# Will this change to a Trainium2 kernel pass its check?

The kernel runs 3 model parts in a row (vith, stable3, phimoe) on the 8 cores of one Trainium2 chip. It is written with Tile and Bass and kept as a source tree under src/, which a build step joins into one file. The check builds it, runs it in the instruction-level simulator with the race detector on, and compares the outputs with a reference. The source before the change passes.

## The change

~~~diff
--- a/src/common/consts.py
+++ b/src/common/consts.py
@@ -11,9 +11,6 @@
         nc.vector.memset(self.filler[:], 0.0)
         self.ones = pool.tile([P, P], BF16, name="ones")
         nc.gpsimd.memset(self.ones[:], 1.0)
-        self.row0 = pool.tile([P, P], BF16, name="row0")
-        nc.gpsimd.memset(self.row0[:], 0.0)
-        nc.gpsimd.memset(self.row0[0:1, :], 1.0)
         self.power = pool.tile([P, 1], F32, name="power")
         nc.gpsimd.memset(self.power[:], -0.5)
         self.mask_q = self._mask(cx, "mask_q", -1, 1)
--- a/src/common/exchange.py
+++ b/src/common/exchange.py
@@ -1,4 +1,4 @@
-from src.common.base import EVERYONE
+from src.common.base import EVERYONE, ROWS
 class Round:
     def __init__(self, cx, bufs, name):
         self.bufs = bufs
@@ -6,13 +6,17 @@
         self.block = cx.tc.collective(replica_groups=EVERYONE, shared_outs=outs, sems=len(outs), stream=name)
         self.cc = self.block.__enter__()
         self.sems = dict(zip(bufs, self.cc.sems))
-    def push(self, name, in_, out=None, **form):
-        inc = self.cc.remote_dma_broadcast_einops(self.bufs[name] if out is None else out, in_, remote_sem=self.sems[name], **form)
+    def _push(self, name, moves, form, pattern, sizes):
+        inc = 0
+        for out, in_ in moves:
+            inc += self.cc.remote_dma_broadcast_einops(out, in_, remote_sem=self.sems[name], sizes=sizes, **{form: pattern})
         self.cc.wait_inc(self.sems[name], inc, acquire=[self.bufs[name]])
-    def gather(self, name, in_, pattern, out=None, **sizes):
-        self.push(name, in_, out, repeat=pattern, sizes=sizes)
-    def deal(self, name, part, blocks, width):
-        self.push(name, part, rearrange="R (S j) (u c) -> S (u j) R c", sizes=dict(u=blocks, c=width))
+    def gather(self, name, moves, pattern, **sizes):
+        self._push(name, moves, "repeat", pattern, sizes)
+    def deal(self, name, part, rows, width):
+        buf = self.bufs[name]
+        moves = [(buf[b * rows : (b + 1) * rows], part[:, :, b * width : (b + 1) * width]) for b in range(buf.shape[0] // rows)]
+        self._push(name, moves, "rearrange", "R (S j) t c -> S (t j) R c", dict(c=width, t=rows // ROWS))
     def close(self):
         self.block.__exit__(None, None, None)
 
--- a/src/common/rows.py
+++ b/src/common/rows.py
@@ -1,28 +1,24 @@
-from src.common.base import ALU, BF16, F32, P, ROWS, spans
+from src.common.base import ALU, BF16, F32, P, spans
 class Blocks:
-    def __init__(self, cx, blocks, name):
+    def __init__(self, cx, blocks, rows, name):
         nc = cx.nc
-        self.n, tiles = blocks, P // (blocks * ROWS)
-        n = tiles * ROWS
-        e = cx.keep.tile([n, tiles, blocks, ROWS], BF16, name=f"{name}_e")
-        src = cx.c.ident[:n, :n].rearrange("p (t j) -> p t j", j=ROWS)
+        self.n, self.rows, self.all = blocks, rows, blocks * rows
+        e = cx.work.tile([rows, blocks, rows], BF16, name=f"{name}_e", tag="setup_e", bufs=1)
         for b in range(blocks):
-            nc.vector.tensor_copy(out=e[:, :, b, :], in_=src)
+            nc.vector.tensor_copy(out=e[:, b, :], in_=cx.c.ident[:rows, :rows])
         ps = cx.ps_m.tile([P, 512], F32, name="mm", tag="mm")
-        flat = e[:].rearrange("p t b j -> p (t b j)")
-        nc.tensor.matmul(ps[:, :P], flat, flat, start=True, stop=True)
-        self.avg = cx.keep.tile([P, P], F32, name=f"{name}_avg")
-        nc.vector.tensor_scalar(out=self.avg[:], in0=ps[:, :P], scalar1=1.0 / blocks, scalar2=None, op0=ALU.mult)
-        sel = cx.keep.tile([blocks, tiles, blocks, ROWS], BF16, name=f"{name}_sel")
-        one = cx.c.ident[:blocks, :blocks].unsqueeze(2).to_broadcast([blocks, blocks, ROWS])
-        for t in range(tiles):
-            nc.vector.tensor_copy(out=sel[:, t, :, :], in_=one)
-        self.sel = sel[:].rearrange("b t c j -> b (t c j)")
+        flat = e[:].rearrange("p b r -> p (b r)")
+        nc.tensor.matmul(ps[: self.all, : self.all], flat, flat, start=True, stop=True)
+        self.avg = cx.keep.tile([self.all, self.all], F32, name=f"{name}_avg")
+        nc.vector.tensor_scalar(out=self.avg[:], in0=ps[: self.all, : self.all], scalar1=1.0 / blocks, scalar2=None, op0=ALU.mult)
+        sel = cx.keep.tile([blocks, blocks, rows], BF16, name=f"{name}_sel")
+        nc.vector.tensor_copy(out=sel[:], in_=cx.c.ident[:blocks, :blocks].unsqueeze(2).to_broadcast([blocks, blocks, rows]))
+        self.sel = sel[:].rearrange("b c r -> b (c r)")
     def spread(self, cx, vec, out, width):
         for a, b in spans(width):
             ps = cx.ps_t.tile([P, 512], F32, name="tp", tag="tp")
-            cx.nc.tensor.matmul(ps[:, : b - a], self.sel, vec[:, a:b], start=True, stop=True)
-            cx.nc.scalar.copy(out=out[:, a:b], in_=ps[:, : b - a])
+            cx.nc.tensor.matmul(ps[: self.all, : b - a], self.sel, vec[:, a:b], start=True, stop=True)
+            cx.nc.scalar.copy(out=out[: self.all, a:b], in_=ps[: self.all, : b - a])
 def summed(cx, ps, got, rows, a, b, extra, moved=()):
     nc = cx.nc
     terms = [(m, x, c, d) for m, x, c, d in moved]
@@ -31,8 +27,8 @@
         terms.append((one[:rows, :rows], t, 0, b - a))
     for i, (m, x, c, d) in enumerate(terms):
         nc.tensor.matmul(ps[:rows, c:d], m, x, start=i == 0, stop=i == len(terms) - 1)
-def row_stats(cx, pieces, rows, blocks, eps, name):
-    nc, pool = cx.nc, cx.work
+def row_stats(cx, pieces, blocks, eps, name):
+    nc, pool, rows = cx.nc, cx.work, blocks.all
     st = pool.tile([P, 4, 6], F32, name=f"{name}_st", tag="ln_st")
     for i, x in enumerate(pieces):
         nc.vector.bn_stats(out=st[:rows, i, :], in_=x)
@@ -41,7 +37,7 @@
     nc.vector.scalar_tensor_tensor(out=mv[:rows, 1:2], in0=mv[:rows, 0:1], scalar=mv[:rows, 0:1], in1=mv[:rows, 1:2], op0=ALU.mult, op1=ALU.add)
     yield
     ps = cx.ps_t.tile([P, 512], F32, name="tp", tag="tp")
-    nc.tensor.matmul(ps[:rows, :2], blocks.avg[:rows, :rows], mv[:rows, :], start=True, stop=True)
+    nc.tensor.matmul(ps[:rows, :2], blocks.avg[:], mv[:rows, :], start=True, stop=True)
     all_ = pool.tile([P, 2], F32, name=f"{name}_all", tag="ln_all")
     nc.vector.tensor_scalar(out=all_[:rows, :], in0=ps[:rows, :2], scalar1=0.0, scalar2=None, op0=ALU.add)
     rs = pool.tile([P, 1], F32, name=f"{name}_rs", tag="ln_rs", bufs=3)
@@ -60,36 +56,30 @@
         at = c.stop
     nc.vector.scalar_tensor_tensor(out=h[:rows, :width], in0=t[:rows, :width], scalar=rs[:rows, 0:1], in1=bias[:rows, :width], op0=ALU.mult, op1=ALU.add)
     return h
-def turned(cx, h, rows, blocks, width, out):
-    nc = cx.nc
-    nb = width // P
-    tiles = rows // (blocks * ROWS)
+def turned(cx, h, blocks, width, out):
+    nc, nb, n = cx.nc, width // P, blocks.rows
     ps = cx.ps_t.tile([P, 8, P], BF16, name="tp", tag="tp")
     for i in range(nb):
-        nc.tensor.transpose(out=ps[:, i, :rows], in_=h[:rows, i * P : (i + 1) * P], identity=cx.c.ident[:rows, :rows])
-    for b in range(blocks):
-        src = ps[:, :nb, :rows].rearrange("p i (t b j) -> p b i t j", t=tiles, b=blocks)[:, b]
-        dst = out[:, b * nb : (b + 1) * nb, :].rearrange("p i (t j) -> p i t j", t=tiles)
-        (nc.vector.tensor_copy if b % 2 else nc.scalar.copy)(out=dst, in_=src)
+        nc.tensor.transpose(out=ps[:, i, : blocks.all], in_=h[: blocks.all, i * P : (i + 1) * P], identity=cx.c.ident[: blocks.all, : blocks.all])
+    for b in range(blocks.n):
+        (nc.vector.tensor_copy if b % 2 else nc.scalar.copy)(out=out[:, b * nb : (b + 1) * nb, :], in_=ps[:, :nb, b * n : (b + 1) * n])
 class Picks:
-    def __init__(self, cx, pairs, few, many, name):
-        nc = cx.nc
-        tiles = P // (many * ROWS)
-        n = tiles * ROWS
-        src = cx.c.ident[:n, :n].rearrange("p (t j) -> p t j", j=ROWS)
+    def __init__(self, cx, pairs, few, pitch, many, name):
+        nc, n = cx.nc, P // many
+        src = cx.c.ident[:n, :n]
         side = []
-        for blocks in (few, many):
-            e = cx.work.tile([n, blocks, tiles, blocks, ROWS], BF16, name=f"{name}_{blocks}", tag=f"{name}_{blocks}", bufs=1)
-            nc.gpsimd.memset(e[:], 0.0)
+        for blocks, step in ((few, pitch), (many, n)):
+            e = cx.work.tile([n, blocks, blocks, step], BF16, name=f"{name}_{blocks}", tag=f"setup_{blocks}", bufs=1)
+            nc.vector.memset(e[:], 0.0)
             for b in range(blocks):
-                nc.gpsimd.tensor_copy(out=e[:, b, :, b, :], in_=src)
+                nc.vector.tensor_copy(out=e[:, b, b, :n], in_=src)
             side.append(e)
-        self.rows = tiles * few * ROWS
+        self.rows = few * pitch
         self.m = cx.arena.tile(name)
         self.at = {p: i for i, p in enumerate(pairs)}
         for p, i in self.at.items():
             ps = cx.ps_t.tile([P, 512], F32, name="tp", tag="tp")
-            l, r = (side[x][:, p[x]].rearrange("p t b j -> p (t b j)") for x in range(2))
+            l, r = (side[x][:, p[x]].rearrange("p b r -> p (b r)") for x in range(2))
             nc.tensor.matmul(ps[: self.rows, :P], l, r, start=True, stop=True)
             nc.vector.tensor_copy(out=self.m[: self.rows, i, :], in_=ps[: self.rows, :P])
     def __getitem__(self, pair):
--- a/src/main.py
+++ b/src/main.py
@@ -1,6 +1,6 @@
 from src.common.base import ALL_AXES
 from src.schedule import Program
-ROWS_SPLIT = ("vith_w_o", "vith_w_down", "stable3_w_o")
+ROWS_SPLIT = ("vith_w_down", "stable3_w_o")
 COLS_SPLIT = ("vith_w_q", "vith_w_k", "vith_w_v", "vith_w_up", "stable3_w_q", "stable3_w_k", "stable3_w_v", "phimoe_gates")
 VECS_SPLIT = ("vith_b_q", "vith_b_k", "vith_b_v", "vith_b_up")
 EXPERTS_SPLIT = ("phimoe_w_gate", "phimoe_w_up", "phimoe_w_down")
--- a/src/memory.py
+++ b/src/memory.py
@@ -9,11 +9,12 @@
     "v_wqkv": ((P, 3, 10, 160), BF16, 0, 0),
     "v_bias": ((P, 3, 160), BF16, 0, 0),
     "s_bias": ((P, 3, 320), BF16, 2, 11),
+    "s_b32": ((P, 20, 32), BF16, 2, 3),
     "mixT0": ((P, 3, P), BF16, 0, 13),
     "mixT1": ((P, 3, P), BF16, 0, 13),
     "v_qkT": ((P, 4, 768), BF16, 0, 1),
     "v_v": ((P, 6, 2, 81), BF16, 0, 1),
-    "v_wo": ((P, 2, 1280), BF16, 0, 1),
+    "v_wo": ((P, 10, 1280), BF16, 0, 4),
     "v_up": ((P, 10, 640), BF16, 0, 7),
     "v_down": ((P, 5, 1280), BF16, 0, 7),
     "s_w": ((P, 3, 10, 320), BF16, 1, 11),
@@ -21,7 +22,8 @@
     "s_wo": ((P, 3, 2560), BF16, 5, 13),
     "s_qkT": ((P, 8, 512), BF16, 7, 13),
     "s_v": ((P, 4, 4, 81), BF16, 7, 13),
-    "s_pick": ((64, 8, P), BF16, 0, 15),
+    "s_pickA": ((64, 8, P), BF16, 0, 13),
+    "s_pickB": ((P, 8, P), BF16, 0, 15),
     "p_g_m": ((P, 512), BF16, 8, 13),
     "p_b_m": ((P, 512), BF16, 8, 13),
     "p_gspread": ((P, 3, 2, P), BF16, 8, 15),
@@ -36,13 +38,13 @@
 for g, n, own, rows, mlp, end, deal, over in (("A", 2, 64, 2, 4, 4, 4, 6), ("B", 4, 128, 4, 5, 7, 7, 9)):
     PLAN |= {
         f"v_own{g}": ((own, 640), BF16, 0, rows),
-        f"v_part{g}": ((P, n, 1280), BF16, 1, rows),
-        f"v_goto{g}": ((own, 8, 640), BF16, 0, rows),
+        f"v_mix{g}": ((P, n, 2, 80), BF16, 1, rows),
+        f"v_goto{g}": ((own // 2, 8, 160), BF16, 0, rows),
         f"v_x1{g}": ((own, 640), F32, rows, over),
         f"v_h{g}": ((P, 10, n * 16), BF16, rows, mlp),
         f"v_hT{g}": ((P, 8, 10, n * 16), BF16, 0, end),
         f"v_hid{g}": ((P, 5, n, P), BF16, mlp, end),
-        f"v_part2{g}": ((P, n, 1280), BF16, mlp, end + 1),
+        f"v_part{g}": ((P, n, 1280), BF16, mlp, end + 1),
         f"v_gotm{g}": ((own, 8, 640), BF16, 0 if g == "A" else 5, over),
         f"v_y{g}": ((own, 640), BF16, over, END),
     }
--- a/src/phimoe/rows.py
+++ b/src/phimoe/rows.py
@@ -2,7 +2,7 @@
 from src.common.base import F32, P
 from src.phimoe import config as C
 def norm(cx, y1, acc, t, avg):
-    for stats in rows.row_stats(cx, [acc], P, avg, C.EPS, "p_m"):
+    for stats in rows.row_stats(cx, [acc], avg, C.EPS, "p_m"):
         if not stats:
             yield
     yield rows.scaled(cx, [y1[:]], *stats, P, t["g_m"], t["b_m"], C.BLOCK, "p_m")
--- a/src/schedule.py
+++ b/src/schedule.py
@@ -19,7 +19,7 @@
         self.A = cx.arena = Arena(cx, PLAN, LIMIT)
         self.stream = Stream(cx)
         self.x1, self.y0 = {}, {}
-        self.y1, self.part, self.buf, self.round = {}, {}, {}, None
+        self.y1, self.buf, self.round = {}, {}, None
     def start(self):
         cx, A = self.cx, self.A
         xs = [A.tile(f"v_x{t}") for t in range(V.TILES)]
@@ -29,8 +29,10 @@
         cx.pid_rows = bass.ds(cx.nc.sync.partition_id() * ROWS, ROWS)
         self.own = {g: v_weights.own_rows(cx, g) for g in V.GROUPS}
         self.vh = Heads(cx, "v", V.HEADS, V.TILES, V.SCALE, False)
-        self.avg2, self.avg4 = Blocks(cx, 2, "avg2"), Blocks(cx, 4, "avg4")
-        self.picks = Picks(cx, list(dict.fromkeys((p[0], p[1]) for p in S.PIECES + S.TAILS)), 2, 4, "s_pick")
+        self.blocks = {g: Blocks(cx, V.BLOCKS, n, f"v_{g}") for g, n in V.ROWS_OF.items()}
+        self.blocks4 = Blocks(cx, S.BLOCKS, P // S.BLOCKS, "s")
+        pairs = list(dict.fromkeys((p[0], p[1]) for p in S.PIECES + S.TAILS))
+        self.picks = {g: Picks(cx, pairs, V.BLOCKS, n, S.BLOCKS, f"s_pick{g}") for g, n in V.ROWS_OF.items()}
         self.turn = Turned(cx)
         self.open("v_gotoA", "v_gotoB", "v_hTA", "v_hTB", "v_gotmA")
         warm(cx, 24)
@@ -42,32 +44,33 @@
         for n in names:
             self.buf[n] = self.cx.dram(f"{n}_all", [CORES, *OUT[n]], BF16) if n in OUT else self.A.tile(n)
         self.round = Round(self.cx, {n: self.buf[n][tuple(slice(None) for _ in self.buf[n].shape)] for n in names}, names[0])
-    def deal_vith(self, name, g):
-        self.round.deal(f"v_got{name}{g}", self.part[g][:].rearrange("p t c -> p (t c)"), 2 * len(V.GROUPS[g]), V.BLOCK)
     def vith_attention(self):
         cx = self.cx
-        self.part = {g: self.A.tile(f"v_part{g}") for g in V.GROUPS}
-        return v_attention.steps(cx, self.vh, self.turn, self.vt["wo"], self.part, lambda g: self.deal_vith("o", g))
+        mix = {g: self.A.tile(f"v_mix{g}") for g in V.GROUPS}
+        def deal(g):
+            self.round.deal(f"v_goto{g}", mix[g][:].rearrange("p t h e -> p t (h e)"), V.ROWS_OF[g], V.COLS)
+        return v_attention.steps(cx, self.vh, mix, deal)
     def vith_rows(self, g):
         cx = self.cx
-        for out in v_rows.attention_out(cx, g, self.buf[f"v_goto{g}"], self.own[g], self.vt, self.avg2):
+        for out in v_rows.attention_out(cx, g, self.buf[f"v_goto{g}"], self.own[g], self.vt, self.blocks[g]):
             yield
         self.x1[g], h = out
         mine = self.A.tile(f"v_h{g}")
-        turned(cx, h, V.ROWS_OF[g], V.BLOCKS, V.BLOCK, mine)
-        self.round.gather(f"v_hT{g}", mine[:], "R p k n -> S p R k n")
+        turned(cx, h, self.blocks[g], V.BLOCK, mine)
+        self.round.gather(f"v_hT{g}", [(self.buf[f"v_hT{g}"][:], mine[:])], "R p k n -> S p R k n")
         yield
     def vith_mlp(self, g):
-        self.part[g] = self.A.tile(f"v_part2{g}")
-        yield from v_mlp.steps(self.cx, g, self.buf[f"v_hT{g}"], self.vt, self.part[g])
-        self.deal_vith("m", g)
+        part = self.A.tile(f"v_part{g}")
+        yield from v_mlp.steps(self.cx, g, self.buf[f"v_hT{g}"], self.vt, part)
+        self.round.deal(f"v_gotm{g}", part[:], V.ROWS_OF[g], V.BLOCK)
     def hand_over(self, g):
         cx = self.cx
-        self.y0[g], pieces = v_rows.layer_out(cx, g, self.buf[f"v_gotm{g}"], self.x1[g], self.vt, self.avg2)
-        for x in s_rows.norm(cx, self.y0[g], pieces, 64, self.avg2):
+        self.y0[g], pieces = v_rows.layer_out(cx, g, self.buf[f"v_gotm{g}"], self.x1[g], self.vt, self.blocks[g])
+        for x in s_rows.norm(cx, self.y0[g], pieces, self.blocks[g]):
             yield
-        out = self.buf[f"s_x{g}"][:].rearrange("p t (b c) -> p (t b) c", b=2)
-        self.round.gather(f"s_x{g}", x[:64, :], "R (u j) c -> S (R j) u c", out, j=ROWS)
+        buf, n = self.buf[f"s_x{g}"], V.ROWS_OF[g]
+        moves = [(buf[:, :, b * V.BLOCK : (b + 1) * V.BLOCK], x[b * n : b * n + 32, :]) for b in range(V.BLOCKS)]
+        self.round.gather(f"s_x{g}", moves, "R (t j) c -> S (R j) t c", t=2)
         yield
     def stable3_qkv(self, g):
         return s_qkv.steps(self.cx, self.sh, g, self.buf[f"s_x{g}"], self.st, self.st["bias"])
@@ -75,41 +78,42 @@
         cx, A = self.cx, self.A
         part, tail = A.tile(f"s_part{g}"), A.tile(f"s_tail{g}")
         yield from s_attention.steps(cx, self.sh, self.turn, g, self.st["wo"], part, tail)
-        self.round.deal(f"s_got{g}", part[:].rearrange("p t c -> p (t c)"), 8, S.NB)
-        self.round.deal(f"s_gott{g}", tail[:].rearrange("p t c -> p (t c)"), 8, S.LB)
+        self.round.deal(f"s_got{g}", part[:], 32, S.NB)
+        self.round.deal(f"s_gott{g}", tail[:], 32, S.LB)
     def stable3_out(self, g):
-        self.y1[g] = s_rows.layer_out(self.cx, g, self.buf[f"s_got{g}"], self.buf[f"s_gott{g}"], self.y0[g], self.picks)
+        self.y1[g] = s_rows.layer_out(self.cx, g, self.buf[f"s_got{g}"], self.buf[f"s_gott{g}"], self.y0[g], self.picks[g])
         yield
     def experts_norm(self):
         cx = self.cx
         yield from self.stable3_out("A")
         y, _, acc = self.y1["A"]
-        for h in p_rows.norm(cx, y, acc, self.pt, self.avg4):
+        for h in p_rows.norm(cx, y, acc, self.pt, self.blocks4):
             yield
         mine = self.A.tile("p_h")
-        turned(cx, h, P, M.BLOCKS, M.BLOCK, mine)
-        self.round.gather("p_hT", mine[:], "R p k n -> S p R k n")
+        turned(cx, h, self.blocks4, M.BLOCK, mine)
+        self.round.gather("p_hT", [(self.buf["p_hT"][:], mine[:])], "R p k n -> S p R k n")
         yield
     def experts(self):
         cx, A = self.cx, self.A
         hid, part = A.tile("p_hid"), A.tile("p_part")
         yield from experts.hidden(cx, self.buf["p_hT"], self.pt, self.gates, hid)
         yield from experts.down(cx, hid, self.pt, part)
-        self.round.deal("p_got", part[:].rearrange("p t c -> p (t c)"), 8, M.BLOCK)
+        self.round.deal("p_got", part[:], 32, M.BLOCK)
         self.y2 = p_rows.layer_out(cx, self.buf["p_got"], self.y1["A"][0])
-    def send(self, rows, n, out, tiles, blocks, width, first, name):
-        cx = self.cx
-        all_ = self.buf[name]
-        self.round.gather(name, rows[:n, :], "R n c -> S R n c")
+    def send(self, rows, n, out, tiles, width, first, name):
+        cx, all_ = self.cx, self.buf[name]
+        self.round.gather(name, [(all_[:, :, :], rows[:])], "R n c -> S R n c")
         o = cx.outs[out].rearrange("(t r j) c -> t r j c", r=CORES, j=ROWS)
-        for i, t in enumerate(tiles):
-            for b in range(blocks):
-                at = (i * blocks + b) * ROWS
+        for b in range(all_.shape[1] // n):
+            for i, t in enumerate(tiles):
+                at = b * n + i * ROWS
                 cx.nc.sync.dma_start(out=o[t, :, :, first + b * width : first + (b + 1) * width], in_=all_[:, at : at + ROWS, :])
+    def send_vith(self, g):
+        self.send(self.y0[g], V.ROWS_OF[g], 0, V.GROUPS[g], V.BLOCK, 0, f"y0{g}")
     def send_stable3(self, g):
         y, z, _ = self.y1[g]
-        self.send(y, P, 1, S.GROUPS[g], 4, S.NB, 0, f"y1{g}")
-        self.send(z, P, 1, S.GROUPS[g], 4, S.LB, S.NEXT, f"z1{g}")
+        self.send(y, 32, 1, S.GROUPS[g], S.NB, 0, f"y1{g}")
+        self.send(z, 32, 1, S.GROUPS[g], S.LB, S.NEXT, f"z1{g}")
     def second_layer(self):
         self.sh = Heads(self.cx, "s", S.HEADS, S.TILES, S.SCALE, True)
     def third_layer(self):
@@ -117,7 +121,7 @@
         self.pt, loads = p_weights.loads(cx)
         self.stream.load(loads + p_weights.expert_loads(cx, self.pt, 0))
     def spread_third(self):
-        p_weights.spread_vectors(self.cx, self.pt, self.avg4)
+        p_weights.spread_vectors(self.cx, self.pt, self.blocks4)
         self.gates = p_weights.spread_gates(self.cx, self.pt["gates"])
     def run(self):
         cx = self.cx
@@ -129,7 +133,7 @@
         self.start()
         self.st, loads = s_weights.loads(cx)
         load(loads)
-        v_weights.spread_vectors(cx, self.vt, self.avg2)
+        v_weights.spread_vectors(cx, self.vt, self.blocks["B"])
         weave(self.vith_attention())
         bias = s_weights.bias_row(cx, self.st)
         weave(bias, {-1: [self.vith_rows("A")]})
@@ -147,9 +151,9 @@
         run(qkv)
         weave(self.stable3_attention("B"), {2: [self.experts_norm()]})
         load(p_weights.down_loads(cx, self.pt))
-        weave(self.experts(), {1: [lambda: self.send(self.y0["A"], 64, 0, V.GROUPS["A"], 2, V.BLOCK, 0, "y0A")],
-            2: [self.stable3_out("B")], 3: [lambda: self.send(self.y0["B"], 128, 0, V.GROUPS["B"], 2, V.BLOCK, 0, "y0B")],
+        weave(self.experts(), {1: [lambda: self.send_vith("A")],
+            2: [self.stable3_out("B")], 3: [lambda: self.send_vith("B")],
             4: [lambda: self.send_stable3("A")], 6: [lambda: self.send_stable3("B")]})
-        self.send(self.y2, P, 2, (0, 1), 4, M.BLOCK, 0, "y2")
+        self.send(self.y2, 32, 2, (0, 1), M.BLOCK, 0, "y2")
         self.round.close()
 
--- a/src/stable3/qkv.py
+++ b/src/stable3/qkv.py
@@ -30,7 +30,7 @@
                 at += b - a
                 for k in range(C.NK):
                     nc.tensor.matmul(out, xT[i][:, k, :], w[:, j, k, a:b], start=k == 0, stop=False)
-                nc.tensor.matmul(out, cx.c.row0[:], bias[:, j, a:b], start=False, stop=True)
+                nc.tensor.matmul(out, cx.c.ones[:], bias[:, j, a:b], start=False, stop=True)
         cos, sin = t["cos"][:, tiles[i], :], t["sin"][:, tiles[i], :]
         turned(cx, nat[i], ps[:, 0, :480].rearrange("p (h e) -> p h e", e=80), 0, 6, cos, sin)
         turned(cx, nat[i], ps[:, 1, :160].rearrange("p (h e) -> p h e", e=80), 6, 2, cos, sin)
--- a/src/stable3/rows.py
+++ b/src/stable3/rows.py
@@ -1,13 +1,14 @@
 from src.common import rows
 from src.common.base import ALU, BF16, F32, P
 from src.stable3 import config as C
-def norm(cx, y0, pieces, n, avg):
-    for stats in rows.row_stats(cx, [p[:n] for p in pieces], n, avg, C.EPS, "s_a"):
+def norm(cx, y0, pieces, blocks):
+    for stats in rows.row_stats(cx, pieces, blocks, C.EPS, "s_a"):
         if not stats:
             yield
     mean, rs = stats
+    n = blocks.all
     x = cx.work.tile([P, 640], BF16, name="s_x", bufs=1)
-    cx.nc.vector.tensor_scalar(out=x[:n, :], in0=y0[:n, :], scalar1=mean[:n, 0:1], scalar2=rs[:n, 0:1], op0=ALU.subtract, op1=ALU.mult)
+    cx.nc.vector.tensor_scalar(out=x[:n, :], in0=y0[:], scalar1=mean[:n, 0:1], scalar2=rs[:n, 0:1], op0=ALU.subtract, op1=ALU.mult)
     yield x
 def layer_out(cx, group, got, tail, y0, picks):
     nc = cx.nc
--- a/src/stable3/weights.py
+++ b/src/stable3/weights.py
@@ -19,14 +19,17 @@
     return [(wo, wo[:n, k, :], cx.ins["stable3_w_o"][k * P : k * P + n, :]) for k, n in enumerate(C.WIDTHS)]
 def bias_row(cx, t):
     nc = cx.nc
-    t["bias"] = cx.arena.tile("s_bias")
-    nc.gpsimd.memset(t["bias"][:], 0.0)
+    bias = t["bias"] = cx.arena.tile("s_bias")
+    terms = [(x, h, k) for h, x in enumerate(("w", "low")) for k in range(C.NK)]
+    vec = cx.arena.tile("s_b32")
+    nc.gpsimd.memset(vec[:], 0.0)
+    nc.gpsimd.tensor_copy(out=vec[:, :, 0:1], in_=t["b_a"][:].rearrange("p h (k o) -> p (h k) o", o=1))
     for i in range(3):
         ps = cx.ps_m.tile([P, 512], F32, name="mm", tag="mm")
-        for k in range(C.NK):
-            for h, x in enumerate(("w", "low")):
-                nc.tensor.matmul(ps[0:1, : C.COLS], t["b_a"][:, h, k : k + 1], t[x][:, i, k, :], start=k == 0 and h == 0, stop=k == C.NK - 1 and h == 1)
-        nc.scalar.copy(out=t["bias"][0:1, i, :], in_=ps[0:1, : C.COLS])
+        for n, (x, h, k) in enumerate(terms):
+            g = n % 4
+            nc.tensor.matmul(ps[32 * g : 32 * g + 32, : C.COLS], vec[:, h * C.NK + k, :], t[x][:, i, k, :], start=n < 4, stop=n >= len(terms) - 4)
+        nc.scalar.copy(out=bias[:, i, :], in_=ps[:, : C.COLS])
         yield i
 def fold(cx, t):
     nc, w, low, g = cx.nc, t["w"], t["low"], t["g_a"]
--- a/src/vith/attention.py
+++ b/src/vith/attention.py
@@ -1,23 +1,15 @@
 from src.common.attention import Unit
 from src.common.base import BF16, P
-from src.common.matmul import wide_rows
 from src.common.order import pipeline
 from src.vith import config as C
-def steps(cx, hs, turn, wo, parts, finished):
+def steps(cx, hs, mixes, finished):
     units, ends = [], {}
     for g, tiles in C.GROUPS.items():
         for i in range(0, len(tiles), 2):
-            mix = cx.work.tile([P, 2, C.HEADS, 80], BF16, name="v_mix", tag="mix", bufs=3)
-            units += [Unit(hs, tiles[i : i + 2], [h], mix) for h in range(C.HEADS)]
-            ends[len(units) - 1] = g, i, i + 2 == len(tiles)
-    def share(u):
-        if u not in ends:
-            return
-        g, i, last = ends[u]
-        lhs = [turn(units[u].mix, j, (128, 32)) for j in range(2)]
-        for j in range(2):
-            wide_rows(cx, lhs[j], lambda k, a, b: wo[:, k, a:b], C.WIDTH, lambda a, b: parts[g][:, i + j, a:b], j)
-        if last:
-            finished(g)
-    return pipeline(len(units), (0, lambda u: units[u].scores()), (1, lambda u: units[u].lift()), (2, lambda u: units[u].blend()), (3, share), (1, lambda u: units[u].weights()))
+            units += [Unit(hs, tiles[i : i + 2], [h], mixes[g][:, i : i + 2]) for h in range(C.HEADS)]
+        ends[len(units) - 1] = g
+    def end(u):
+        if u in ends:
+            finished(ends[u])
+    return pipeline(len(units), (0, lambda u: units[u].scores()), (1, lambda u: units[u].lift()), (2, lambda u: units[u].blend()), (2, end), (1, lambda u: units[u].weights()))
 
--- a/src/vith/config.py
+++ b/src/vith/config.py
@@ -9,5 +9,5 @@
 EPS = 1e-6
 SCALE = 0.111803399
 GROUPS = {"A": (2, 3), "B": (4, 5, 0, 1)}
-ROWS_OF = {"A": 64, "B": 128}
+ROWS_OF = {"A": 32, "B": 64}
 
--- a/src/vith/qkv.py
+++ b/src/vith/qkv.py
@@ -17,7 +17,7 @@
         out = ps[:, : 3 * C.COLS].rearrange("p (i n) -> p i n", i=3)
         for k in range(C.NK):
             nc.tensor.matmul(out, hT[t][:, k, :], w[:, :, k, :], start=k == 0, stop=False)
-        nc.tensor.matmul(out, cx.c.row0[:], bias[:], start=False, stop=True)
+        nc.tensor.matmul(out, cx.c.ones[:], bias[:], start=False, stop=True)
         nat[t] = cx.work.tile([P, 2 * C.HEADS, 80], BF16, name="v_nat")
         nc.scalar.copy(out=nat[t][:].rearrange("p h e -> p (h e)"), in_=ps[:, : 2 * C.COLS])
         nc.scalar.copy(out=hs.v[:, t, :, :80], in_=ps[:, 2 * C.COLS : 3 * C.COLS].rearrange("p (h e) -> p h e", h=C.HEADS))
--- a/src/vith/rows.py
+++ b/src/vith/rows.py
@@ -1,30 +1,44 @@
 from src.common import rows
-from src.common.base import F32, P, spans
+from src.common.base import BF16, F32, P, spans
 from src.vith import config as C
 HALF = 320
 def attention_out(cx, group, got, own, t, blocks):
     nc, n = cx.nc, C.ROWS_OF[group]
+    tp = cx.ps_t.tile([P, 16, 64], BF16, name="tp", tag="tp")
+    flat = got[:].rearrange("r s c -> r (s c)")
+    for k in range(C.NK):
+        nc.tensor.transpose(out=tp[:, k, :n], in_=flat[:, k * P : (k + 1) * P], identity=cx.c.ident[:n, :n])
+    mT = cx.work.tile([P, C.NK, 64], BF16, name="v_mT", bufs=1)
+    nc.vector.tensor_copy(out=mT[:, :5, :n], in_=tp[:, :5, :n])
+    nc.scalar.copy(out=mT[:, 5:, :n], in_=tp[:, 5 : C.NK, :n])
     x1 = cx.arena.tile(f"v_x1{group}")
     ps = cx.ps_s.tile([P, 2, 512], F32, name="sc", tag="sc")
     pieces = []
     for i, (a, b) in enumerate(spans(C.BLOCK, HALF)):
-        bias = [(blocks.sel[:, :n], t["b_o"][:, a:b], 0, b - a)]
-        rows.summed(cx, ps[:, i, :], got, n, a, b, [own], bias)
-        pieces.append(ps[:n, i, : b - a])
-        nc.scalar.copy(out=x1[:n, a:b], in_=pieces[-1])
-    for stats in rows.row_stats(cx, pieces, n, blocks, C.EPS, "v_m"):
+        out = ps[: blocks.all, i, : b - a]
+        terms = [(cx.c.ident[: blocks.all], [own[:, a:b]] * C.BLOCKS), (blocks.sel, [t["b_o"][:, a:b]] * C.BLOCKS)]
+        terms += [(mT[:, k, :n], [t["wo"][:, k, x * C.BLOCK + a : x * C.BLOCK + b] for x in range(C.BLOCKS)]) for k in range(C.NK)]
+        for k, (lhs, rhs) in enumerate(terms):
+            for x in range(C.BLOCKS):
+                part = slice(x * n, (x + 1) * n)
+                nc.tensor.matmul(out[part], lhs[:, part] if k < 2 else lhs, rhs[x], start=k == 0, stop=k == len(terms) - 1)
+        pieces.append(out)
+        nc.scalar.copy(out=x1[:, a:b], in_=out)
+        if i == 0:
+            yield
+    for stats in rows.row_stats(cx, pieces, blocks, C.EPS, "v_m"):
         if not stats:
             yield
-    yield x1, rows.scaled(cx, [x1[:n, :]], *stats, n, t["g_m"], t["b_m"], C.BLOCK, "v_m")
+    yield x1, rows.scaled(cx, [x1[:]], *stats, blocks.all, t["g_m"], t["b_m"], C.BLOCK, "v_m")
 def layer_out(cx, group, got, x1, t, blocks):
-    nc, n = cx.nc, C.ROWS_OF[group]
+    nc, n = cx.nc, blocks.all
     y = cx.arena.tile(f"v_y{group}")
     ps = cx.ps_s.tile([P, 2, 512], F32, name="sc", tag="sc")
     pieces = []
     for i, (a, b) in enumerate(spans(C.BLOCK, HALF)):
-        bias = [(blocks.sel[:, :n], t["b_down"][:, a:b], 0, b - a)]
+        bias = [(blocks.sel, t["b_down"][:, a:b], 0, b - a)]
         rows.summed(cx, ps[:, i, :], got, n, a, b, [x1], bias)
         pieces.append(ps[:n, i, : b - a])
-        nc.scalar.copy(out=y[:n, a:b], in_=pieces[-1])
+        nc.scalar.copy(out=y[:, a:b], in_=pieces[-1])
     return y, pieces
 
--- a/src/vith/weights.py
+++ b/src/vith/weights.py
@@ -33,12 +33,8 @@
     ins, t = cx.ins, {}
     for n in ("wo", "up", "down"):
         t[n] = cx.arena.tile(f"v_{n}")
-    nc = cx.nc
-    nc.gpsimd.memset(t["wo"][32:64, 1, :], 0.0)
-    nc.gpsimd.memset(t["wo"][64:, 1, :], 0.0)
     t["b_up"] = cx.keep.tile([P, C.NM], BF16, name="v_b_up")
-    w_o = ins["vith_w_o"]
-    loads = [(t["wo"], t["wo"][:, 0, :], w_o[0:P, :]), (t["wo"], t["wo"][: C.COLS - P, 1, :], w_o[P:, :])]
+    loads = [(t["wo"], t["wo"][:], ins["vith_w_o"].rearrange("(k p) n -> p k n", p=P))]
     for n in ("b_o", "g_m", "b_m", "b_down"):
         t[n] = cx.keep.tile([C.BLOCKS, C.BLOCK], BF16, name=f"v_{n}_row")
         loads.append((t[n], t[n][:], ins[f"vith_{n}"].rearrange("(b c) -> b c", b=C.BLOCKS)))
@@ -51,12 +47,12 @@
         row, t[n] = t[n], cx.arena.tile(f"v_{n}")
         blocks.spread(cx, row, t[n], C.BLOCK)
 def own_rows(cx, group):
-    tiles = C.GROUPS[group]
+    tiles, n = C.GROUPS[group], C.ROWS_OF[group]
     x = cx.arena.tile(f"v_own{group}")
     src = cx.ins["vith_x"].rearrange("(t p) (b c) -> t b p c", p=P, b=C.BLOCKS)
-    for i, t in enumerate(tiles):
-        for b in range(C.BLOCKS):
-            at = (i * C.BLOCKS + b) * ROWS
+    for b in range(C.BLOCKS):
+        for i, t in enumerate(tiles):
+            at = b * n + i * ROWS
             cx.nc.sync.dma_start(out=x[at : at + ROWS, :], in_=src[t, b, cx.pid_rows, :])
     return x
 
~~~

## Review

The diff lays rows out block first, yet spreads the vith vectors once with blocks["B"], and both groups still pass t["g_m"] and t["b_m"] to rows.scaled. This look reads src/common/rows.py around the diff's hunks: which rows of gain and bias does scaled take for a group of 64 rows, and how do spread, row_stats and summed work?

~~~text
$ cat -n src/common/rows.py | sed -n '1,76p'
1	from src.common.base import ALU, BF16, F32, P, ROWS, spans
2	class Blocks:
3	    def __init__(self, cx, blocks, name):
4	        nc = cx.nc
5	        self.n, tiles = blocks, P // (blocks * ROWS)
6	        n = tiles * ROWS
7	        e = cx.keep.tile([n, tiles, blocks, ROWS], BF16, name=f"{name}_e")
8	        src = cx.c.ident[:n, :n].rearrange("p (t j) -> p t j", j=ROWS)
9	        for b in range(blocks):
10	            nc.vector.tensor_copy(out=e[:, :, b, :], in_=src)
11	        ps = cx.ps_m.tile([P, 512], F32, name="mm", tag="mm")
12	        flat = e[:].rearrange("p t b j -> p (t b j)")
13	        nc.tensor.matmul(ps[:, :P], flat, flat, start=True, stop=True)
14	        self.avg = cx.keep.tile([P, P], F32, name=f"{name}_avg")
15	        nc.vector.tensor_scalar(out=self.avg[:], in0=ps[:, :P], scalar1=1.0 / blocks, scalar2=None, op0=ALU.mult)
16	        sel = cx.keep.tile([blocks, tiles, blocks, ROWS], BF16, name=f"{name}_sel")
17	        one = cx.c.ident[:blocks, :blocks].unsqueeze(2).to_broadcast([blocks, blocks, ROWS])
18	        for t in range(tiles):
19	            nc.vector.tensor_copy(out=sel[:, t, :, :], in_=one)
20	        self.sel = sel[:].rearrange("b t c j -> b (t c j)")
21	    def spread(self, cx, vec, out, width):
22	        for a, b in spans(width):
23	            ps = cx.ps_t.tile([P, 512], F32, name="tp", tag="tp")
24	            cx.nc.tensor.matmul(ps[:, : b - a], self.sel, vec[:, a:b], start=True, stop=True)
25	            cx.nc.scalar.copy(out=out[:, a:b], in_=ps[:, : b - a])
26	def summed(cx, ps, got, rows, a, b, extra, moved=()):
27	    nc = cx.nc
28	    terms = [(m, x, c, d) for m, x, c, d in moved]
29	    for t in [t[:rows, a:b] for t in extra] + [got[:rows, r, a:b] for r in range(8)]:
30	        one = cx.c.ident_f if t.dtype == F32 else cx.c.ident
31	        terms.append((one[:rows, :rows], t, 0, b - a))
32	    for i, (m, x, c, d) in enumerate(terms):
33	        nc.tensor.matmul(ps[:rows, c:d], m, x, start=i == 0, stop=i == len(terms) - 1)
34	def row_stats(cx, pieces, rows, blocks, eps, name):
35	    nc, pool = cx.nc, cx.work
36	    st = pool.tile([P, 4, 6], F32, name=f"{name}_st", tag="ln_st")
37	    for i, x in enumerate(pieces):
38	        nc.vector.bn_stats(out=st[:rows, i, :], in_=x)
39	    mv = pool.tile([P, 2], F32, name=f"{name}_mv", tag="ln_mv", bufs=3)
40	    nc.vector.bn_aggr(out=mv[:rows, :], in_=st[:rows, : len(pieces), :])
41	    nc.vector.scalar_tensor_tensor(out=mv[:rows, 1:2], in0=mv[:rows, 0:1], scalar=mv[:rows, 0:1], in1=mv[:rows, 1:2], op0=ALU.mult, op1=ALU.add)
42	    yield
43	    ps = cx.ps_t.tile([P, 512], F32, name="tp", tag="tp")
44	    nc.tensor.matmul(ps[:rows, :2], blocks.avg[:rows, :rows], mv[:rows, :], start=True, stop=True)
45	    all_ = pool.tile([P, 2], F32, name=f"{name}_all", tag="ln_all")
46	    nc.vector.tensor_scalar(out=all_[:rows, :], in0=ps[:rows, :2], scalar1=0.0, scalar2=None, op0=ALU.add)
47	    rs = pool.tile([P, 1], F32, name=f"{name}_rs", tag="ln_rs", bufs=3)
48	    nc.vector.scalar_tensor_tensor(out=rs[:rows, :], in0=all_[:rows, 0:1], scalar=all_[:rows, 0:1], in1=all_[:rows, 1:2], op0=ALU.mult, op1=ALU.subtract, reverse1=True)
49	    nc.vector.tensor_scalar(out=rs[:rows, :], in0=rs[:rows, :], scalar1=eps, scalar2=None, op0=ALU.add)
50	    nc.gpsimd.tensor_tensor(out=rs[:rows, :], in0=rs[:rows, :], in1=cx.c.power[:rows, :], op=ALU.pow)
51	    yield all_, rs
52	def scaled(cx, pieces, mean, rs, rows, gain, bias, width, name):
53	    nc = cx.nc
54	    h = cx.work.tile([P, 640], BF16, name=f"{name}_h", tag="rows_h", bufs=1)
55	    t = cx.work.tile([P, 640], F32, name=f"{name}_t", tag="rows_t", bufs=1)
56	    at = 0
57	    for x in pieces:
58	        c = slice(at, at + x.shape[-1])
59	        nc.vector.scalar_tensor_tensor(out=t[:rows, c], in0=x, scalar=mean[:rows, 0:1], in1=gain[:rows, c], op0=ALU.subtract, op1=ALU.mult)
60	        at = c.stop
61	    nc.vector.scalar_tensor_tensor(out=h[:rows, :width], in0=t[:rows, :width], scalar=rs[:rows, 0:1], in1=bias[:rows, :width], op0=ALU.mult, op1=ALU.add)
62	    return h
63	def turned(cx, h, rows, blocks, width, out):
64	    nc = cx.nc
65	    nb = width // P
66	    tiles = rows // (blocks * ROWS)
67	    ps = cx.ps_t.tile([P, 8, P], BF16, name="tp", tag="tp")
68	    for i in range(nb):
69	        nc.tensor.transpose(out=ps[:, i, :rows], in_=h[:rows, i * P : (i + 1) * P], identity=cx.c.ident[:rows, :rows])
70	    for b in range(blocks):
71	        src = ps[:, :nb, :rows].rearrange("p i (t b j) -> p b i t j", t=tiles, b=blocks)[:, b]
72	        dst = out[:, b * nb : (b + 1) * nb, :].rearrange("p i (t j) -> p i t j", t=tiles)
73	        (nc.vector.tensor_copy if b % 2 else nc.scalar.copy)(out=dst, in_=src)
74	class Picks:
75	    def __init__(self, cx, pairs, few, many, name):
76	        nc = cx.nc
~~~

Lines 59 and 61 of src/common/rows.py take gain[:rows] and bias[:rows], a prefix. With the diff, spread of blocks["B"] fills rows 0-63 with block 0 and 64-127 with block 1, while group A holds block 1 in rows 32-63. This look reads src/vith/weights.py, a file of the diff: are g_m and b_m really the vectors spread, with different blocks, and where is wo loaded?

~~~text
$ cat -n src/vith/weights.py | sed -n '1,64p'
1	from src.common.base import ALU, BF16, F32, P, ROWS
2	from src.vith import config as C
3	def first_loads(cx, xs):
4	    ins, t = cx.ins, {}
5	    t["g_a"] = cx.keep.tile([P, C.NK], BF16, name="v_g_a")
6	    t["b_a"] = cx.keep.tile([P, C.NK], BF16, name="v_b_a")
7	    t["row"] = cx.keep.tile([1, 3, C.COLS], BF16, name="v_bqkv")
8	    t["raw"] = cx.arena.tile("v_raw")
9	    rows = [(x, x[:], ins["vith_x"][i * P : (i + 1) * P, :]) for i, x in enumerate(xs)]
10	    vec = [(t[n], t[n][:], ins[f"vith_{n}"].rearrange("(p k) -> p k", k=C.NK)) for n in ("g_a", "b_a")]
11	    bias = [(t["row"], t["row"][:, i, :], ins[f"vith_b_{n}"].rearrange("(o n) -> o n", o=1)) for i, n in enumerate("qkv")]
12	    w = [(t["raw"], t["raw"][:, i, :, :], ins[f"vith_w_{n}"].rearrange("(p k) n -> p k n", k=C.NK)) for i, n in enumerate("qkv")]
13	    return t, rows[:1] + w + vec + bias + rows[1:]
14	def fold_qkv(cx, t):
15	    nc, raw = cx.nc, t["raw"]
16	    ps = cx.ps_m.tile([P, 512], F32, name="mm", tag="mm")
17	    out = ps[0:1, : 3 * C.COLS].rearrange("p (i n) -> p i n", i=3)
18	    w = cx.arena.tile("v_wqkv")
19	    gain = cx.keep.tile([P, C.NK], F32, name="v_gain")
20	    nc.vector.tensor_copy(out=gain[:], in_=t["g_a"][:])
21	    for k in range(C.NK):
22	        nc.tensor.matmul(out, t["b_a"][:, k : k + 1], raw[:, :, k, :], start=k == 0, stop=False)
23	        if k % 2:
24	            nc.scalar.mul(w[:, :, k, :], raw[:, :, k, :], gain[:, k : k + 1])
25	        else:
26	            nc.vector.tensor_scalar(out=w[:, :, k, :], in0=raw[:, :, k, :], scalar1=gain[:, k : k + 1], scalar2=None, op0=ALU.mult)
27	    nc.tensor.matmul(out, cx.c.ones[0:1, 0:1], t["row"][:], start=False, stop=True)
28	    bias = cx.arena.tile("v_bias")
29	    nc.gpsimd.memset(bias[:], 0.0)
30	    nc.scalar.copy(out=bias[0:1], in_=out)
31	    return w, bias
32	def rest_loads(cx):
33	    ins, t = cx.ins, {}
34	    for n in ("wo", "up", "down"):
35	        t[n] = cx.arena.tile(f"v_{n}")
36	    nc = cx.nc
37	    nc.gpsimd.memset(t["wo"][32:64, 1, :], 0.0)
38	    nc.gpsimd.memset(t["wo"][64:, 1, :], 0.0)
39	    t["b_up"] = cx.keep.tile([P, C.NM], BF16, name="v_b_up")
40	    w_o = ins["vith_w_o"]
41	    loads = [(t["wo"], t["wo"][:, 0, :], w_o[0:P, :]), (t["wo"], t["wo"][: C.COLS - P, 1, :], w_o[P:, :])]
42	    for n in ("b_o", "g_m", "b_m", "b_down"):
43	        t[n] = cx.keep.tile([C.BLOCKS, C.BLOCK], BF16, name=f"v_{n}_row")
44	        loads.append((t[n], t[n][:], ins[f"vith_{n}"].rearrange("(b c) -> b c", b=C.BLOCKS)))
45	    loads += [(t["b_up"], t["b_up"][:], ins["vith_b_up"].rearrange("(m p) -> p m", p=P))]
46	    loads += [(t["up"], t["up"][:], ins["vith_w_up"].rearrange("(k p) n -> p k n", p=P))]
47	    loads += [(t["down"], t["down"][:], ins["vith_w_down"].rearrange("(m p) n -> p m n", p=P))]
48	    return t, loads
49	def spread_vectors(cx, t, blocks):
50	    for n in ("g_m", "b_m"):
51	        row, t[n] = t[n], cx.arena.tile(f"v_{n}")
52	        blocks.spread(cx, row, t[n], C.BLOCK)
53	def own_rows(cx, group):
54	    tiles = C.GROUPS[group]
55	    x = cx.arena.tile(f"v_own{group}")
56	    src = cx.ins["vith_x"].rearrange("(t p) (b c) -> t b p c", p=P, b=C.BLOCKS)
57	    for i, t in enumerate(tiles):
58	        for b in range(C.BLOCKS):
59	            at = (i * C.BLOCKS + b) * ROWS
60	            cx.nc.sync.dma_start(out=x[at : at + ROWS, :], in_=src[t, b, cx.pid_rows, :])
61	    return x
~~~

Yes: src/vith/weights.py:50-52 spreads g_m and b_m once, by the blocks passed in, so group A's rows 32-63 would take block 0; v_bias is zero below row 0 (29-30). Open hazards: arena bytes of v_wo, v_mix, s_b32, s_pickA and s_pickB; lost waits; stage order; the semaphore sum; partition limits. This look reads src/memory.py, in the diff: what LIMIT, lifetimes and sizes does the plan have?

~~~text
$ cat -n src/memory.py | sed -n '1,80p'
1	from src.common.base import BF16, F32, P
2	LIMIT = 154 * 1024
3	END = 16
4	PLAN = {f"v_x{t}": ((P, 1280), BF16, 0, 0) for t in range(6)}
5	PLAN |= {f"v_{n}": ((P, 640), BF16, 0, 4) for n in ("g_m", "b_m")}
6	PLAN |= {f"p_{n}{x}": ((P, 16, 448), BF16, 12 if x else 8, END) for n in ("gate", "up") for x in range(2)}
7	PLAN |= {
8	    "v_raw": ((P, 3, 10, 160), BF16, 0, 0),
9	    "v_wqkv": ((P, 3, 10, 160), BF16, 0, 0),
10	    "v_bias": ((P, 3, 160), BF16, 0, 0),
11	    "s_bias": ((P, 3, 320), BF16, 2, 11),
12	    "mixT0": ((P, 3, P), BF16, 0, 13),
13	    "mixT1": ((P, 3, P), BF16, 0, 13),
14	    "v_qkT": ((P, 4, 768), BF16, 0, 1),
15	    "v_v": ((P, 6, 2, 81), BF16, 0, 1),
16	    "v_wo": ((P, 2, 1280), BF16, 0, 1),
17	    "v_up": ((P, 10, 640), BF16, 0, 7),
18	    "v_down": ((P, 5, 1280), BF16, 0, 7),
19	    "s_w": ((P, 3, 10, 320), BF16, 1, 11),
20	    "s_low": ((P, 3, 10, 320), BF16, 1, 4),
21	    "s_wo": ((P, 3, 2560), BF16, 5, 13),
22	    "s_qkT": ((P, 8, 512), BF16, 7, 13),
23	    "s_v": ((P, 4, 4, 81), BF16, 7, 13),
24	    "s_pick": ((64, 8, P), BF16, 0, 15),
25	    "p_g_m": ((P, 512), BF16, 8, 13),
26	    "p_b_m": ((P, 512), BF16, 8, 13),
27	    "p_gspread": ((P, 3, 2, P), BF16, 8, 15),
28	    "p_down": ((P, 7, 2048), BF16, 14, END),
29	    "p_h": ((P, 16, 32), BF16, 13, 14),
30	    "p_hT": ((P, 8, 16, 32), BF16, 10, 15),
31	    "p_hid": ((P, 7, 2, P), BF16, 14, END),
32	    "p_part": ((P, 2, 2048), BF16, 14, END),
33	    "p_got": ((P, 8, 512), BF16, 10, END),
34	    "p_y": ((P, 512), BF16, END, END),
35	}
36	for g, n, own, rows, mlp, end, deal, over in (("A", 2, 64, 2, 4, 4, 4, 6), ("B", 4, 128, 4, 5, 7, 7, 9)):
37	    PLAN |= {
38	        f"v_own{g}": ((own, 640), BF16, 0, rows),
39	        f"v_part{g}": ((P, n, 1280), BF16, 1, rows),
40	        f"v_goto{g}": ((own, 8, 640), BF16, 0, rows),
41	        f"v_x1{g}": ((own, 640), F32, rows, over),
42	        f"v_h{g}": ((P, 10, n * 16), BF16, rows, mlp),
43	        f"v_hT{g}": ((P, 8, 10, n * 16), BF16, 0, end),
44	        f"v_hid{g}": ((P, 5, n, P), BF16, mlp, end),
45	        f"v_part2{g}": ((P, n, 1280), BF16, mlp, end + 1),
46	        f"v_gotm{g}": ((own, 8, 640), BF16, 0 if g == "A" else 5, over),
47	        f"v_y{g}": ((own, 640), BF16, over, END),
48	    }
49	for g, over, qkv, att, deal, out in (("A", 6, 8, 10, 11, 13), ("B", 9, 11, 12, 14, 15)):
50	    PLAN |= {
51	        f"s_x{g}": ((P, 2, 1280), BF16, 5, qkv),
52	        f"s_part{g}": ((P, 2, 2048), BF16, att, deal + 1),
53	        f"s_tail{g}": ((P, 2, 512), BF16, att, deal + 1),
54	        f"s_got{g}": ((P, 8, 512), BF16, 10, out),
55	        f"s_gott{g}": ((P, 8, 128), BF16, 10, out),
56	        f"s_y{g}": ((P, 512), BF16, out, END),
57	        f"s_z{g}": ((P, 128), BF16, out, END),
58	    }
~~~

LIMIT is 157696 bytes (memory.py:2), and v_g_m and v_b_m are one tile each for both groups, steps 0-4 (line 5). The new sums at steps 0, 1, 4 and 12 stay under it, but placement may leave gaps. This look greps for the arena and the pools: where are tiles placed, and which pools have which tags?

~~~text
$ grep -rnE 'class |LIMIT|tile_pool|tag=|collective\(|def pipeline|def weave|def dram' src
src/stable3/rows.py:15:    ps = cx.ps_s.tile([P, 2, 512], F32, name="sc", tag="sc")
src/stable3/attention.py:8:    mix = cx.work.tile([P, 2, C.HEADS, 80], BF16, name="s_mix", tag="mix", bufs=3)
src/stable3/weights.py:25:        ps = cx.ps_m.tile([P, 512], F32, name="mm", tag="mm")
src/stable3/qkv.py:21:        out = xT[i] = cx.work.tile([P, C.NK, P], BF16, name="s_xT", tag="hT")
src/stable3/qkv.py:25:        ps = cx.ps_s.tile([P, 2, 512], F32, name="sc", tag="sc")
src/schedule.py:11:from src.memory import LIMIT, PLAN
src/schedule.py:16:class Program:
src/schedule.py:19:        self.A = cx.arena = Arena(cx, PLAN, LIMIT)
src/common/norm.py:5:    st = pool.tile([P, len(pieces), 6], F32, name=f"{name}_st", tag="ln_st")
src/common/norm.py:8:    mv = pool.tile([P, 2], F32, name=f"{name}_mv", tag="ln_mv", bufs=3)
src/common/norm.py:10:    rs = pool.tile([P, 1], F32, name=f"{name}_rs", tag="ln_rs", bufs=3)
src/common/norm.py:15:    xh = cx.work.tile([P, width], BF16, name=f"{name}_xh", tag=f"ln_xh{width}", bufs=3)
src/common/norm.py:22:        ps = cx.ps_t.tile([P, 8, P], BF16, name="tp", tag="tp")
src/common/arena.py:35:class Arena:
src/common/stream.py:2:class Stream:
src/common/order.py:1:def pipeline(n, *stages):
src/common/order.py:7:def weave(main, fillers=()):
src/common/rows.py:2:class Blocks:
src/common/rows.py:11:        ps = cx.ps_m.tile([P, 512], F32, name="mm", tag="mm")
src/common/rows.py:23:            ps = cx.ps_t.tile([P, 512], F32, name="tp", tag="tp")
src/common/rows.py:36:    st = pool.tile([P, 4, 6], F32, name=f"{name}_st", tag="ln_st")
src/common/rows.py:39:    mv = pool.tile([P, 2], F32, name=f"{name}_mv", tag="ln_mv", bufs=3)
src/common/rows.py:43:    ps = cx.ps_t.tile([P, 512], F32, name="tp", tag="tp")
src/common/rows.py:45:    all_ = pool.tile([P, 2], F32, name=f"{name}_all", tag="ln_all")
src/common/rows.py:47:    rs = pool.tile([P, 1], F32, name=f"{name}_rs", tag="ln_rs", bufs=3)
src/common/rows.py:54:    h = cx.work.tile([P, 640], BF16, name=f"{name}_h", tag="rows_h", bufs=1)
src/common/rows.py:55:    t = cx.work.tile([P, 640], F32, name=f"{name}_t", tag="rows_t", bufs=1)
src/common/rows.py:67:    ps = cx.ps_t.tile([P, 8, P], BF16, name="tp", tag="tp")
src/common/rows.py:74:class Picks:
src/common/rows.py:82:            e = cx.work.tile([n, blocks, tiles, blocks, ROWS], BF16, name=f"{name}_{blocks}", tag=f"{name}_{blocks}", bufs=1)
src/common/rows.py:91:            ps = cx.ps_t.tile([P, 512], F32, name="tp", tag="tp")
src/common/consts.py:2:class Consts:
src/common/attention.py:5:class Heads:
src/common/attention.py:17:        ps = cx.ps_t.tile([P, 8, P], BF16, name="tp", tag="tp")
src/common/attention.py:21:class Unit:
src/common/attention.py:30:        self.neg = cx.work.tile([P, 2, nh], BF16, name=f"{hs.name}_neg", tag=f"{hs.name}_neg", bufs=3)
src/common/attention.py:34:            ps = cx.ps_s.tile([P, 2 * BANK], F32, name="sc", tag="sc")
src/common/attention.py:49:            ps = cx.ps_t.tile([P, BANK], F32, name="tp", tag="tp")
src/common/attention.py:64:        self.prob = cx.work.tile([P, self.nh, self.keys[1], 2 * P], BF16, name=f"{hs.name}_prob", tag="prob")
src/common/attention.py:73:            ps = cx.ps_m.tile([P, BANK], F32, name="mm", tag="mm")
(64 lines in all)
~~~

The grep lists Arena at src/common/arena.py:35 and the tags, but tile placement was not in those lines. This look reads src/common/arena.py from its top: how does it give offsets to tiles by lifetime?

~~~text
$ cat -n src/common/arena.py | sed -n '1,75p'
1	import random
2	from src.common.base import BF16, F32
3	GRAIN = 32
4	def bytes_of(shape, dtype):
5	    n = 4 if dtype == F32 else 2
6	    for d in shape[1:]:
7	        n *= d
8	    return -(-n // GRAIN) * GRAIN
9	def _first_fit(plan, order):
10	    at = {}
11	    for name in order:
12	        shape, dtype, first, last = plan[name]
13	        size = bytes_of(shape, dtype)
14	        taken = sorted((at[m], at[m] + bytes_of(*plan[m][:2])) for m in at if plan[m][2] <= last and first <= plan[m][3])
15	        pos = 0
16	        for a, b in taken:
17	            if pos + size <= a:
18	                break
19	            pos = max(pos, b)
20	        at[name] = pos
21	    return at, max(at[n] + bytes_of(*plan[n][:2]) for n in at)
22	def place(plan, limit, tries=400):
23	    rng = random.Random(1)
24	    size = {n: bytes_of(*plan[n][:2]) for n in plan}
25	    best = None
26	    for i in range(tries):
27	        noise = {n: size[n] * (1 + (i > 0) * rng.uniform(-0.6, 0.6)) for n in plan}
28	        at, top = _first_fit(plan, sorted(plan, key=lambda n: (-noise[n], plan[n][2], n)))
29	        if best is None or top < best[1]:
30	            best = at, top
31	        if best[1] <= limit:
32	            return best[0]
33	    need = max((sum(size[n] for n in plan if plan[n][2] <= ph <= plan[n][3]), ph) for ph in range(20))
34	    raise AssertionError(f"arena: {best[1]} bytes, limit {limit}; {need[0]} are live in phase {need[1]}")
35	class Arena:
36	    def __init__(self, cx, plan, limit):
37	        self.plan, self.at = plan, place(plan, limit)
38	        self.top = max(self.at[n] + bytes_of(*plan[n][:2]) for n in plan)
39	        self.pool = cx.pool("arena", 1)
40	    def tile(self, name):
41	        shape, dtype, _, _ = self.plan[name]
42	        return self.pool.tile(list(shape), dtype, name=name, offset=self.at[name])
~~~

The diff changes send and the deal calls in src/schedule.py, so this look reads its lines 16-48: in which order do the steps run?

~~~text
$ cat -n src/schedule.py | sed -n '16,48p'
16	class Program:
17	    def __init__(self, tc, ins, outs):
18	        cx = self.cx = Context(tc, ins, outs)
19	        self.A = cx.arena = Arena(cx, PLAN, LIMIT)
20	        self.stream = Stream(cx)
21	        self.x1, self.y0 = {}, {}
22	        self.y1, self.part, self.buf, self.round = {}, {}, {}, None
23	    def start(self):
24	        cx, A = self.cx, self.A
25	        xs = [A.tile(f"v_x{t}") for t in range(V.TILES)]
26	        first, loads = v_weights.first_loads(cx, xs)
27	        self.vt, rest = v_weights.rest_loads(cx)
28	        self.stream.load(loads + rest)
29	        cx.pid_rows = bass.ds(cx.nc.sync.partition_id() * ROWS, ROWS)
30	        self.own = {g: v_weights.own_rows(cx, g) for g in V.GROUPS}
31	        self.vh = Heads(cx, "v", V.HEADS, V.TILES, V.SCALE, False)
32	        self.avg2, self.avg4 = Blocks(cx, 2, "avg2"), Blocks(cx, 4, "avg4")
33	        self.picks = Picks(cx, list(dict.fromkeys((p[0], p[1]) for p in S.PIECES + S.TAILS)), 2, 4, "s_pick")
34	        self.turn = Turned(cx)
35	        self.open("v_gotoA", "v_gotoB", "v_hTA", "v_hTB", "v_gotmA")
36	        warm(cx, 24)
37	        w, bias = v_weights.fold_qkv(cx, first)
38	        run(v_qkv.steps(cx, self.vh, w, bias, xs))
39	    def open(self, *names):
40	        if self.round:
41	            self.round.close()
42	        for n in names:
43	            self.buf[n] = self.cx.dram(f"{n}_all", [CORES, *OUT[n]], BF16) if n in OUT else self.A.tile(n)
44	        self.round = Round(self.cx, {n: self.buf[n][tuple(slice(None) for _ in self.buf[n].shape)] for n in names}, names[0])
45	    def deal_vith(self, name, g):
46	        self.round.deal(f"v_got{name}{g}", self.part[g][:].rearrange("p t c -> p (t c)"), 2 * len(V.GROUPS[g]), V.BLOCK)
47	    def vith_attention(self):
48	        cx = self.cx
~~~

Placement is first fit over at most 400 orders (arena.py:26-34), so an unlucky gap stays open: step 12 sums to about 152608 of 157696. The order after line 48 was not shown. This look reads reference.py: are vith g_m and b_m random per column, so that block 0 taken for block 1 would change results, and how do they enter the layer?

~~~text
$ cat -n reference.py | sed -n '1,80p'
1	"""3 layers in a row; each one after the first takes a block of the output before it, and every output is returned.
2	1. One ViT-H/14 layer on 768 positions.
3	2. One StableLM-3B-4E1T layer on a 512-token prompt: the attention half.
4	3. The expert half of one Phi-tiny-MoE-style layer on 256 tokens.
5	"""
6	import jax
7	import jax.numpy as jnp
8	kernel_name = 'stack_vith_stable3_phimoe'
9	
10	def _draw(key, shape, scale, shift):
11	    return (shift + scale * jax.random.normal(key, shape, jnp.float32)).astype(jnp.bfloat16)
12	
13	def _angles(first, count, width, base):
14	    steps = base ** (-jnp.arange(0, width, 2, dtype=jnp.float32) / width)
15	    return jnp.arange(first, first + count, dtype=jnp.float32)[:, None] * steps[None, :]
16	
17	def _gates(key, tokens, experts, picks):
18	    logits = jax.random.normal(key, (tokens, experts), jnp.float32)
19	    cut = jnp.sort(logits, axis=-1)[:, experts - picks][:, None]
20	    return jax.nn.softmax(jnp.where(logits >= cut, logits, -jnp.inf), axis=-1)
21	
22	def setup_inputs():
23	    ks = jax.random.split(jax.random.key(0), 33)
24	    return {'vith_x': _draw(ks[0], (768, 1280), 1.0, 0.0), 'vith_g_a': _draw(ks[1], (1280,), 0.1, 1.0), 'vith_b_a': _draw(ks[2], (1280,), 0.1, 0.0), 'vith_w_q': _draw(ks[3], (1280, 1280), 0.036336, 0.0), 'vith_b_q': _draw(ks[4], (1280,), 0.1, 0.0), 'vith_w_k': _draw(ks[5], (1280, 1280), 0.036336, 0.0), 'vith_b_k': _draw(ks[6], (1280,), 0.1, 0.0), 'vith_w_v': _draw(ks[7], (1280, 1280), 0.027951, 0.0), 'vith_b_v': _draw(ks[8], (1280,), 0.1, 0.0), 'vith_w_o': _draw(ks[9], (1280, 1280), 0.055902, 0.0), 'vith_b_o': _draw(ks[10], (1280,), 0.1, 0.0), 'vith_g_m': _draw(ks[11], (1280,), 0.1, 1.0), 'vith_b_m': _draw(ks[12], (1280,), 0.1, 0.0), 'vith_w_up': _draw(ks[13], (1280, 5120), 0.027951, 0.0), 'vith_b_up': _draw(ks[14], (5120,), 0.1, 0.0), 'vith_w_down': _draw(ks[15], (5120, 1280), 0.013975, 0.0), 'vith_b_down': _draw(ks[16], (1280,), 0.1, 0.0), 'stable3_g_a': _draw(ks[19], (2560,), 0.1, 
25	
26	def _ln(v, gain, bias, eps):
27	    c = v - jnp.mean(v, axis=-1, keepdims=True)
28	    return c * jax.lax.rsqrt(jnp.mean(c * c, axis=-1, keepdims=True) + eps) * gain + bias
29	
30	def _turn_stable3(v, cos, sin):
31	    n = cos.shape[-1]
32	    lo, hi, rest = (v[..., :n].copy(), v[..., n:2 * n].copy(), v[..., 2 * n:].copy())
33	    return jnp.concatenate([lo * cos - hi * sin, hi * cos + lo * sin, rest], axis=-1)
34	
35	def _vith(x, g_a, b_a, w_q, b_q, w_k, b_k, w_v, b_v, w_o, b_o, g_m, b_m, w_up, b_up, w_down, b_down):
36	    x, g_a, b_a, w_q, b_q, w_k, b_k, w_v, b_v, w_o, b_o, g_m, b_m, w_up, b_up, w_down, b_down = (a.astype(jnp.float32) for a in (x, g_a, b_a, w_q, b_q, w_k, b_k, w_v, b_v, w_o, b_o, g_m, b_m, w_up, b_up, w_down, b_down))
37	    h = _ln(x, g_a, b_a, 1e-06)
38	    q = (h @ w_q + b_q).reshape(768, 16, 1, 80)
39	    k = (h @ w_k + b_k).reshape(768, 16, 80)
40	    val = (h @ w_v + b_v).reshape(768, 16, 80)
41	    s = jnp.einsum('tkge,rke->kgtr', q, k) * 0.111803399
42	    mix = jnp.einsum('kgtr,rke->tkge', jax.nn.softmax(s, axis=-1), val).reshape(768, 1280)
43	    y = mix @ w_o + b_o
44	    x = x + y
45	    h = _ln(x, g_m, b_m, 1e-06)
46	    pre = h @ w_up + b_up
47	    hid = jax.nn.gelu(pre, approximate=True)
48	    y = hid @ w_down + b_down
49	    x = x + y
50	    return x.astype(jnp.bfloat16)
51	
52	def _stable3(x, g_a, b_a, w_q, w_k, w_v, w_o, cos, sin):
53	    x, g_a, b_a, w_q, w_k, w_v, w_o, cos, sin = (a.astype(jnp.float32) for a in (x, g_a, b_a, w_q, w_k, w_v, w_o, cos, sin))
54	    h = _ln(x, g_a, b_a, 1e-06)
55	    q = (h @ w_q).reshape(512, 32, 1, 80)
56	    k = (h @ w_k).reshape(512, 32, 80)
57	    val = (h @ w_v).reshape(512, 32, 80)
58	    q = _turn_stable3(q, cos[:, None, None, :], sin[:, None, None, :])
59	    k = _turn_stable3(k, cos[:, None, :], sin[:, None, :])
60	    s = jnp.einsum('tkge,rke->kgtr', q, k) * 0.111803399
61	    gap = jnp.arange(512)[:, None] - jnp.arange(512)[None, :]
62	    s = jnp.where(gap >= 0, s, -jnp.inf)
63	    mix = jnp.einsum('kgtr,rke->tkge', jax.nn.softmax(s, axis=-1), val).reshape(512, 2560)
64	    y = mix @ w_o
65	    x = x + y
66	    return x.astype(jnp.bfloat16)
67	
68	def _phimoe(x, g_m, b_m, w_gate, w_up, w_down, gates):
69	    x, g_m, b_m, w_gate, w_up, w_down, gates = (a.astype(jnp.float32) for a in (x, g_m, b_m, w_gate, w_up, w_down, gates))
70	    h = _ln(x, g_m, b_m, 1e-06)
71	    hid = jax.nn.silu(jnp.einsum('td,xdf->xtf', h, w_gate)) * jnp.einsum('td,xdf->xtf', h, w_up)
72	    y = jnp.einsum('tx,xtd->td', gates, jnp.einsum('xtf,xfd->xtd', hid, w_down))
73	    x = x + y
74	    return x.astype(jnp.bfloat16)
75	
76	def reference(vith_x, vith_g_a, vith_b_a, vith_w_q, vith_b_q, vith_w_k, vith_b_k, vith_w_v, vith_b_v, vith_w_o, vith_b_o, vith_g_m, vith_b_m, vith_w_up, vith_b_up, vith_w_down, vith_b_down, stable3_g_a, stable3_b_a, stable3_w_q, stable3_w_k, stable3_w_v, stable3_w_o, stable3_cos, stable3_sin, phimoe_g_m, phimoe_b_m, phimoe_w_gate, phimoe_w_up, phimoe_w_down, phimoe_gates):
77	    y0 = _vith(vith_x, vith_g_a, vith_b_a, vith_w_q, vith_b_q, vith_w_k, vith_b_k, vith_w_v, vith_b_v, vith_w_o, vith_b_o, vith_g_m, vith_b_m, vith_w_up, vith_b_up, vith_w_down, vith_b_down)
78	    y1 = _stable3(jnp.concatenate([y0[256:, :], y0[256:, :1280]], axis=1), stable3_g_a, stable3_b_a, stable3_w_q, stable3_w_k, stable3_w_v, stable3_w_o, stable3_cos, stable3_sin)
79	    y2 = _phimoe(y1[:256, :2048], phimoe_g_m, phimoe_b_m, phimoe_w_gate, phimoe_w_up, phimoe_w_down, phimoe_gates)
80	    return (y0, y1, y2)
~~~

No run is printed so far, so error and tolerance were not shown. Byte limits outside the arena remain open: the diff adds v_mT of 1280 bytes and the setup tags to cx.work, and more avg and sel tiles to cx.keep. This look greps src/common for the pools and bufs those tiles come from: how many buffers has each pool, and where are pools opened?

~~~text
$ grep -rnE 'pool\(|self\.(work|keep|ps_t|ps_m|ps_s)|def dram|work\.tile|keep\.tile|priority|release' src/common
src/common/norm.py:15:    xh = cx.work.tile([P, width], BF16, name=f"{name}_xh", tag=f"ln_xh{width}", bufs=3)
src/common/arena.py:39:        self.pool = cx.pool("arena", 1)
src/common/rows.py:7:        e = cx.keep.tile([n, tiles, blocks, ROWS], BF16, name=f"{name}_e")
src/common/rows.py:14:        self.avg = cx.keep.tile([P, P], F32, name=f"{name}_avg")
src/common/rows.py:16:        sel = cx.keep.tile([blocks, tiles, blocks, ROWS], BF16, name=f"{name}_sel")
src/common/rows.py:54:    h = cx.work.tile([P, 640], BF16, name=f"{name}_h", tag="rows_h", bufs=1)
src/common/rows.py:55:    t = cx.work.tile([P, 640], F32, name=f"{name}_t", tag="rows_t", bufs=1)
src/common/rows.py:82:            e = cx.work.tile([n, blocks, tiles, blocks, ROWS], BF16, name=f"{name}_{blocks}", tag=f"{name}_{blocks}", bufs=1)
src/common/consts.py:22:        t = cx.keep.tile([P, P], BF16, name=name)
src/common/attention.py:30:        self.neg = cx.work.tile([P, 2, nh], BF16, name=f"{hs.name}_neg", tag=f"{hs.name}_neg", bufs=3)
src/common/attention.py:64:        self.prob = cx.work.tile([P, self.nh, self.keys[1], 2 * P], BF16, name=f"{hs.name}_prob", tag="prob")
src/common/attention.py:91:            inv = cx.work.tile([P, n, nh, 1], F32, name=f"{hs.name}_inv", tag="att_inv")
src/common/context.py:7:        self.keep = self.pool("keep", 1)
src/common/context.py:8:        self.work = self.pool("work", 2)
src/common/context.py:9:        self.ps_t = self.psum("ps_t", 2)
src/common/context.py:10:        self.ps_m = self.psum("ps_m", 2)
src/common/context.py:11:        self.ps_s = self.psum("ps_s", 2)
src/common/context.py:13:    def pool(self, name, bufs):
src/common/context.py:14:        return self.stack.enter_context(self.tc.sbuf_pool(name=name, bufs=bufs))
src/common/context.py:16:        return self.stack.enter_context(self.tc.psum_pool(name=name, bufs=bufs))
src/common/context.py:17:    def dram(self, name, shape, dtype):
~~~

context.py:7-11 shows one buffer for keep and two for work and each PSUM pool; bytes outside the arena were not shown and stay open. The diff's extra yield in attention_out now holds an sc tile across a step. This look reads the run order in src/schedule.py, named in the diff: beside which main steps do the rows of A and B run, and is spread_vectors called again?

~~~text
$ cat -n src/schedule.py | sed -n '113,156p'
113	    def second_layer(self):
114	        self.sh = Heads(self.cx, "s", S.HEADS, S.TILES, S.SCALE, True)
115	    def third_layer(self):
116	        cx = self.cx
117	        self.pt, loads = p_weights.loads(cx)
118	        self.stream.load(loads + p_weights.expert_loads(cx, self.pt, 0))
119	    def spread_third(self):
120	        p_weights.spread_vectors(self.cx, self.pt, self.avg4)
121	        self.gates = p_weights.spread_gates(self.cx, self.pt["gates"])
122	    def run(self):
123	        cx = self.cx
124	        with cx.tc.manual_schedule():
125	            self.order()
126	        cx.close()
127	    def order(self):
128	        cx, load = self.cx, self.stream.load
129	        self.start()
130	        self.st, loads = s_weights.loads(cx)
131	        load(loads)
132	        v_weights.spread_vectors(cx, self.vt, self.avg2)
133	        weave(self.vith_attention())
134	        bias = s_weights.bias_row(cx, self.st)
135	        weave(bias, {-1: [self.vith_rows("A")]})
136	        fold = s_weights.fold(cx, self.st)
137	        weave(self.vith_mlp("A"), {0: [fold], 2: [self.vith_rows("B")]})
138	        self.open("s_xA", "v_gotmB", "s_xB")
139	        load(s_weights.out_loads(cx, self.st))
140	        weave(self.vith_mlp("B"), {2: [self.hand_over("A")], 6: [self.second_layer]})
141	        self.third_layer()
142	        weave(self.stable3_qkv("A"), {2: [self.hand_over("B")], 3: [self.spread_third]})
143	        self.open("s_gotA", "s_gottA", "p_hT", "s_gotB", "s_gottB", "p_got", *OUT)
144	        qkv = self.stable3_qkv("B")
145	        weave(self.stable3_attention("A"), {0: [some(qkv, 2)]})
146	        load(p_weights.expert_loads(cx, self.pt, 1))
147	        run(qkv)
148	        weave(self.stable3_attention("B"), {2: [self.experts_norm()]})
149	        load(p_weights.down_loads(cx, self.pt))
150	        weave(self.experts(), {1: [lambda: self.send(self.y0["A"], 64, 0, V.GROUPS["A"], 2, V.BLOCK, 0, "y0A")],
151	            2: [self.stable3_out("B")], 3: [lambda: self.send(self.y0["B"], 128, 0, V.GROUPS["B"], 2, V.BLOCK, 0, "y0B")],
152	            4: [lambda: self.send_stable3("A")], 6: [lambda: self.send_stable3("B")]})
153	        self.send(self.y2, P, 2, (0, 1), 4, M.BLOCK, 0, "y2")
154	        self.round.close()
~~~

Lines 127-154 show spread_vectors once at 132, after start and before both rows steps (135 for A, 137 for B), and no second spread of vith vectors. The diff also drops the vith use of Turned, so mixT may lose a write that stable3 relies on. This look greps for mixT, Turned, wide_rows and memset: who fills the padding rows of mixT and of the s_wo tile?

~~~text
$ grep -rnE 'mixT|Turned|def wide_rows|memset|def __call__|b_m"\]|g_m"\]|spread_vectors|v_g_m|v_b_m' src
src/stable3/weights.py:18:    cx.nc.gpsimd.memset(wo[64:, 2, :], 0.0)
src/stable3/weights.py:23:    nc.gpsimd.memset(t["bias"][:], 0.0)
src/schedule.py:3:from src.common.attention import Heads, Turned
src/schedule.py:34:        self.turn = Turned(cx)
src/schedule.py:120:        p_weights.spread_vectors(self.cx, self.pt, self.avg4)
src/schedule.py:132:        v_weights.spread_vectors(cx, self.vt, self.avg2)
src/common/rows.py:83:            nc.gpsimd.memset(e[:], 0.0)
src/common/consts.py:6:        nc.gpsimd.memset(self.ident[:], 0.0)
src/common/consts.py:11:        nc.vector.memset(self.filler[:], 0.0)
src/common/consts.py:13:        nc.gpsimd.memset(self.ones[:], 1.0)
src/common/consts.py:15:        nc.gpsimd.memset(self.row0[:], 0.0)
src/common/consts.py:16:        nc.gpsimd.memset(self.row0[0:1, :], 1.0)
src/common/consts.py:18:        nc.gpsimd.memset(self.power[:], -0.5)
src/common/consts.py:23:        cx.nc.gpsimd.memset(t[:], 0.0)
src/common/attention.py:11:        nc.gpsimd.memset(self.v[:, :, :, HEAD : HEAD + 1], 1.0)
src/common/attention.py:13:        nc.vector.memset(clear, 0.0)
src/common/attention.py:14:        nc.vector.memset(self.qkT[LIFT : LIFT + 1, heads:, :], 1.0)
src/common/attention.py:95:class Turned:
src/common/attention.py:97:        self.cx, self.tiles, self.next = cx, [cx.arena.tile(f"mixT{i}") for i in range(2)], 0
src/common/attention.py:99:            cx.nc.gpsimd.memset(t[:], 0.0)
src/common/attention.py:100:    def __call__(self, mix, i, widths):
src/common/matmul.py:2:def wide_rows(cx, lhs, rhs, width, put, turn):
src/vith/rows.py:18:    yield x1, rows.scaled(cx, [x1[:n, :]], *stats, n, t["g_m"], t["b_m"], C.BLOCK, "v_m")
src/vith/weights.py:29:    nc.gpsimd.memset(bias[:], 0.0)
src/vith/weights.py:37:    nc.gpsimd.memset(t["wo"][32:64, 1, :], 0.0)
src/vith/weights.py:38:    nc.gpsimd.memset(t["wo"][64:, 1, :], 0.0)
src/vith/weights.py:49:def spread_vectors(cx, t, blocks):
src/phimoe/rows.py:8:    yield rows.scaled(cx, [y1[:]], *stats, P, t["g_m"], t["b_m"], C.BLOCK, "p_m")
src/phimoe/weights.py:25:def spread_vectors(cx, t, blocks):
src/memory.py:12:    "mixT0": ((P, 3, P), BF16, 0, 13),
src/memory.py:13:    "mixT1": ((P, 3, P), BF16, 0, 13),
~~~

Attention.py:97-99 answers: mixT is zeroed whole at start, and weights.py:18 zeroes the s_wo padding, so that hazard is closed. The grep also shows one vith use of g_m and b_m, src/vith/rows.py:18, and one vith spread call, schedule.py:132. The diff gives Unit a slice of v_mix, sent at stage 2; this look asks at which stage, and by which lines, does blend write it?

~~~text
$ cat -n src/common/attention.py | sed -n '62,112p'
62	        hs, cx = self.hs, self.hs.cx
63	        nc, full = cx.nc, self.pair[0] if hs.causal else hs.tiles
64	        self.prob = cx.work.tile([P, self.nh, self.keys[1], 2 * P], BF16, name=f"{hs.name}_prob", tag="prob")
65	        jobs = [[(x, j), (x, j + 1)] for x in range(self.nh) for j in range(0, full, 2)]
66	        if hs.causal:
67	            jobs += [[(x, full) for x in range(a, min(a + 2, self.nh))] for a in range(0, self.nh, 2)]
68	            jobs += [[(x, full + 1) for x in range(self.nh)]]
69	        for job in jobs:
70	            first = P if hs.causal and job[0][1] == self.pair[1] else 0
71	            diag = hs.causal and job[0][1] >= full
72	            w = 2 * P - first
73	            ps = cx.ps_m.tile([P, BANK], F32, name="mm", tag="mm")
74	            view = ps[:, : len(job) * w].rearrange("p (n q) -> p n q", q=w)
75	            for n, (x, j) in enumerate(job):
76	                self._score_T(view[:, n, :], self.heads[x], j, first, diag)
77	            (x0, j0), (x1, j1) = job[0], job[-1]
78	            dst = self.prob[:, x0, j0 : j1 + 1, first:] if x0 == x1 else self.prob[:, x0 : x1 + 1, j0, first:]
79	            nc.scalar.activation(dst, view, ACT.Exp, scale=hs.scale)
80	    def blend(self):
81	        hs, cx = self.hs, self.hs.cx
82	        nc, nh, E = cx.nc, self.nh, HEAD + 1
83	        for tiles in ([(0, 1)] if 2 * nh * E <= BANK else [(0,), (1,)]):
84	            n = len(tiles)
85	            ps = cx.ps_t.tile([P, BANK], F32, name="tp", tag="tp")
86	            out = ps[:, : n * nh * E].rearrange("p (i h e) -> p i h e", i=n, h=nh)
87	            for y, i in enumerate(tiles):
88	                for x, h in enumerate(self.heads):
89	                    for j in range(self.keys[i]):
90	                        nc.tensor.matmul(out[:, y, x, :], self.prob[:, x, j, i * P : (i + 1) * P], hs.v[:, j, h, :], start=j == 0, stop=j == self.keys[i] - 1)
91	            inv = cx.work.tile([P, n, nh, 1], F32, name=f"{hs.name}_inv", tag="att_inv")
92	            nc.vector.reciprocal(out=inv[:], in_=out[:, :, :, HEAD:])
93	            dst = self.mix[:, tiles[0] : tiles[-1] + 1, self.h, :]
94	            nc.vector.tensor_tensor(out=dst, in0=out[:, :, :, :HEAD], in1=inv[:].to_broadcast([P, n, nh, HEAD]), op=ALU.mult)
95	class Turned:
96	    def __init__(self, cx):
97	        self.cx, self.tiles, self.next = cx, [cx.arena.tile(f"mixT{i}") for i in range(2)], 0
98	        for t in self.tiles:
99	            cx.nc.gpsimd.memset(t[:], 0.0)
100	    def __call__(self, mix, i, widths):
101	        cx, n, last = self.cx, len(widths), widths[-1]
102	        nc, mT = cx.nc, self.tiles[self.next]
103	        self.next ^= 1
104	        ps = cx.ps_t.tile([P, 8, P], BF16, name="tp", tag="tp")
105	        flat = mix[:, i, :, :].rearrange("p h e -> p (h e)")
106	        for k, w in enumerate(widths):
107	            nc.tensor.transpose(out=ps[:w, k, :], in_=flat[:, k * P : k * P + w], identity=cx.c.ident[:])
108	        nc.vector.tensor_copy(out=mT[:, : n - 1, :], in_=ps[:, : n - 1, :])
109	        nc.vector.tensor_copy(out=mT[:last, n - 1, :], in_=ps[:last, n - 1, :])
110	        return [mT[:, k, :] for k in range(n)]
~~~

Lines 93-94 of attention.py answer: blend writes mix, and the diff lists blend before end at the same stage 2, and end sends the group's mix; pipeline itself was not read. Picks and the row order of y0 also change. This look reads src/stable3/rows.py: do layer_out's slices agree with 64 or 128 rows and few*pitch in Picks?

~~~text
$ cat -n src/stable3/rows.py | sed -n '1,36p'
1	from src.common import rows
2	from src.common.base import ALU, BF16, F32, P
3	from src.stable3 import config as C
4	def norm(cx, y0, pieces, n, avg):
5	    for stats in rows.row_stats(cx, [p[:n] for p in pieces], n, avg, C.EPS, "s_a"):
6	        if not stats:
7	            yield
8	    mean, rs = stats
9	    x = cx.work.tile([P, 640], BF16, name="s_x", bufs=1)
10	    cx.nc.vector.tensor_scalar(out=x[:n, :], in0=y0[:n, :], scalar1=mean[:n, 0:1], scalar2=rs[:n, 0:1], op0=ALU.subtract, op1=ALU.mult)
11	    yield x
12	def layer_out(cx, group, got, tail, y0, picks):
13	    nc = cx.nc
14	    y, z = cx.arena.tile(f"s_y{group}"), cx.arena.tile(f"s_z{group}")
15	    ps = cx.ps_s.tile([P, 2, 512], F32, name="sc", tag="sc")
16	    for i, (pieces, g, w, out) in enumerate(((C.PIECES, got, C.NB, y), (C.TAILS, tail, C.LB, z))):
17	        moved = [(picks[a, b], y0[: picks.rows, c0 : c0 + n], at, at + n) for a, b, at, n, c0 in pieces]
18	        rows.summed(cx, ps[:, i, :], g, P, 0, w, [], moved)
19	        nc.scalar.copy(out=out[:], in_=ps[:, i, :w])
20	    return y, z, ps[:, 0, :]
~~~

Line 17 of src/stable3/rows.py slices y0 to picks.rows, which the diff sets to few*pitch: 2*32 = 64 for A and 2*64 = 128 for B, equal to the y0 heights, so that hazard is closed on shapes. The open question is how the changed kernel ends: does the layout of g_m and b_m for group A decide the check?

## Verdict

1. The change sends attention mix instead of partial products, keeps the whole w_o on each core, and lays rows out block first (b*n + i*ROWS) instead of tile first.
2. Before, each 32 rows held 16 of block 0 and 16 of block 1 (rows.py:7-20), so A's 64 rows were a true prefix of the 128-row spread.
3. Now spread_vectors runs once with blocks["B"] (schedule.py:132; the grep shows no second vith spread). Its sel puts block 0 in rows 0-63. v_g_m and v_b_m are one tile each (memory.py:5).
4. Group A has n = 32, so rows 32-63 hold block 1. scaled reads gain[:rows] and bias[:rows] (rows.py:59, 61) with rows = 64, so these rows get block 0's vectors. B matches.
5. reference.py:24 draws both per column at scale 0.1, so A's MLP input is wrong, and y0 and later layers follow. The tolerance was not seen; the error is likely above it.
6. Closed: s_bias and v_bias with ones (the vec padding and the bias rows are zeroed), mixT padding (attention.py:99), Picks heights.
7. Open: arena first fit (step 12 sums to about 152608 of 157696 bytes), bytes outside the arena, PSUM starts on partition parts, summed semaphore increments, and pipeline order inside stage 2. Each likely holds. The gain layout weighs most: the kernel likely runs and gives wrong values.

Forecast: wrong values.

## The check

~~~text
tile_stack_vith_stable3_phimoe.py: 29 modules, 1065 lines
Relative error of output 0 in the simulator: 4.260e-02
Relative error of output 1 in the simulator: 7.402e-02
Relative error of output 2 in the simulator: 9.730e-02
E   AssertionError: relative error 4.260016e-02 > 2e-2 in output 0
E   assert 0.04260016300210125 < 0.02
1 failed
~~~

## Finding the cause

The run ended with relative errors 0.0426, 0.0740 and 0.0973 and no race or memory message, in line with wrong gains for group A. The repair gives each group its own gain and bias tiles. This look reads src/common/order.py, listed by the earlier grep: does weave finish its fillers, so that group A's tiles can end at step 2, before the mlp of A?

~~~text
$ cat -n src/common/order.py | sed -n '1,40p'
1	def pipeline(n, *stages):
2	    for step in range(n + max(lag for lag, _ in stages)):
3	        for lag, f in stages:
4	            if 0 <= step - lag < n:
5	                f(step - lag)
6	        yield step
7	def weave(main, fillers=()):
8	    live, fillers = [], dict(fillers)
9	    def fill(step):
10	        for f in fillers.get(step, ()):
11	            if hasattr(f, "__next__"):
12	                live.append(f)
13	            else:
14	                f()
15	        for g in [g for g in live if next(g, live) is live]:
16	            live.remove(g)
17	    fill(-1)
18	    for step, _ in enumerate(main):
19	        fill(step)
20	    run(*live)
21	def run(*gens):
22	    for g in gens:
23	        for _ in g:
24	            pass
25	def chain(*gens):
26	    for g in gens:
27	        yield from g
28	def some(gen, n):
29	    for _ in range(n):
30	        if next(gen, gen) is gen:
31	            return
32	        yield
~~~

Line 20 of src/common/order.py runs the fillers still in live to their end before weave returns, so group A's rows end before the mlp of A starts, and a tile for A may end at step 2. This patch asks whether separate g_m and b_m tiles for A and B, each spread with its own blocks, bring all three outputs under the tolerance of 2e-2.

The message names output 0 with relative error 0.0426 against 0.02; outputs 1 and 2 are computed from it. The change made rows block first and dropped the tile-first order in which 64 rows were a valid prefix of 128. Its line v_weights.spread_vectors(cx, self.vt, self.blocks["B"]) still fills a single v_g_m and v_b_m, with block 0 in rows 0-63 and block 1 in rows 64-127. Group A has n = 32, so its rows 32-63 are block 1, but rows.scaled reads gain[:rows] and bias[:rows] with rows = 64 and gives them the vectors of block 0. The second half of the columns of A's normalised rows is then scaled and shifted by the wrong vectors before the MLP.

~~~diff
--- a/src/memory.py
+++ b/src/memory.py
@@ -2,7 +2,7 @@
 LIMIT = 154 * 1024
 END = 16
 PLAN = {f"v_x{t}": ((P, 1280), BF16, 0, 0) for t in range(6)}
-PLAN |= {f"v_{n}": ((P, 640), BF16, 0, 4) for n in ("g_m", "b_m")}
+PLAN |= {f"v_{n}{g}": ((rows, 640), BF16, 0, last) for n in ("g_m", "b_m") for g, rows, last in (("A", 64, 2), ("B", P, 4))}
 PLAN |= {f"p_{n}{x}": ((P, 16, 448), BF16, 12 if x else 8, END) for n in ("gate", "up") for x in range(2)}
 PLAN |= {
     "v_raw": ((P, 3, 10, 160), BF16, 0, 0),
--- a/src/schedule.py
+++ b/src/schedule.py
@@ -133,7 +133,7 @@
         self.start()
         self.st, loads = s_weights.loads(cx)
         load(loads)
-        v_weights.spread_vectors(cx, self.vt, self.blocks["B"])
+        v_weights.spread_vectors(cx, self.vt, self.blocks)
         weave(self.vith_attention())
         bias = s_weights.bias_row(cx, self.st)
         weave(bias, {-1: [self.vith_rows("A")]})
--- a/src/vith/rows.py
+++ b/src/vith/rows.py
@@ -29,7 +29,7 @@
     for stats in rows.row_stats(cx, pieces, blocks, C.EPS, "v_m"):
         if not stats:
             yield
-    yield x1, rows.scaled(cx, [x1[:]], *stats, blocks.all, t["g_m"], t["b_m"], C.BLOCK, "v_m")
+    yield x1, rows.scaled(cx, [x1[:]], *stats, blocks.all, t[f"g_m{group}"], t[f"b_m{group}"], C.BLOCK, "v_m")
 def layer_out(cx, group, got, x1, t, blocks):
     nc, n = cx.nc, blocks.all
     y = cx.arena.tile(f"v_y{group}")
--- a/src/vith/weights.py
+++ b/src/vith/weights.py
@@ -44,8 +44,9 @@
     return t, loads
 def spread_vectors(cx, t, blocks):
     for n in ("g_m", "b_m"):
-        row, t[n] = t[n], cx.arena.tile(f"v_{n}")
-        blocks.spread(cx, row, t[n], C.BLOCK)
+        for g in C.GROUPS:
+            t[n + g] = cx.arena.tile(f"v_{n}{g}")
+            blocks[g].spread(cx, t[n], t[n + g], C.BLOCK)
 def own_rows(cx, group):
     tiles, n = C.GROUPS[group], C.ROWS_OF[group]
     x = cx.arena.tile(f"v_own{group}")
~~~

The kernel likely builds, since the two tiles for A add 2560 bytes in steps 0 to 2 only, and all three outputs likely come under 2e-2, as the rows of group A then take the gain and bias of their own block.

~~~text
tile_stack_vith_stable3_phimoe.py: 29 modules, 1066 lines
Relative error of output 0 in the simulator: 3.379e-03
Relative error of output 1 in the simulator: 5.009e-03
Relative error of output 2 in the simulator: 6.045e-03
1 passed
~~~

The fix was run again with one part left out at a time (lines of the changed kernel):
- src/memory.py:5: needed; without it: E   KeyError: 'v_g_mA'
- src/schedule.py:136: needed; without it: E   TypeError: 'common_rows__Blocks' object is not subscriptable
- src/vith/rows.py:32: needed; without it: E   IndexError: slice (None, Some(64), None) for dimension 0 is out of range [0, 2] for [2, 640]
- src/vith/weights.py:47: needed; without it: E   KeyError: 'v_g_m'

## Why

The change laid rows out block first, yet src/schedule.py still filled one v_g_m and one v_b_m, with blocks["B"]: block 0 in rows 0-63, block 1 in rows 64-127. Group A's block 1 sits in rows 32-63, and scaled in src/common/rows.py reads gain[:rows] and bias[:rows] with 64 rows, so those rows took block 0's vectors. Output 0 came out at relative error 0.0426 against 0.02. With separate tiles for A and B, each spread by its own blocks, it fell to 0.0034 and the check passed; the runs do not separate the gain's share from the bias's. In these versions, reading the first rows of the gain and bias tiles held where they followed the group's own block order, whether in shared tile-first tiles or in tiles per group, and failed where they followed the other group's.

Read before the verdict: src/common/rows.py:1-76, src/vith/weights.py:1-64, src/memory.py:1-80, src/common/arena.py:1-75, src/schedule.py:16-48, reference.py:1-80, src/schedule.py:113-156, src/common/attention.py:62-112, src/stable3/rows.py:1-36.
